# Will this change to a Trainium2 kernel pass its check?

The kernel runs 3 model parts in a row (siglip, confl, internlm) on the 8 cores of one Trainium2 chip. It is written with Tile and Bass and kept as a source tree under src/, which a build step joins into one file. The check builds it, runs it in the instruction-level simulator with the race detector on, and compares the outputs with a reference. The source before the change passes.

## The change

~~~diff
--- a/src/common/plan.py
+++ b/src/common/plan.py
@@ -14,7 +14,7 @@
 def tables():
     yield chain(0, 2176, ("ident", [128, 128], BF), ("sel", [128, 2, 32], BF), ("gsum", [128, 128], F), ("selg", [4, 128], BF), ("perm", [128, 128], BF),
                 ("fold", [128, 32], F), ("ident32", [128, 128], F), ("eps", [128, 4], F))
-    yield chain(2176, 11072, ("colS", [128, 18], BF), ("vecS", [128, 64], F), ("vecC", [128, 128], F),
+    yield chain(2176, 11072, ("colS", [128, 18], BF), ("colC", [128, 96], BF), ("vecS", [128, 64], F), ("vecC", [128, 96], F), ("taps", [128, 15], F),
                 ("brow", [4, 8, 288], BF), ("gout", [128, 2, 256], F), ("qkvb", [128, 6], F))
     yield chain(11072, 22528, ("xown", [128, 2, 288], F), ("xn0", [128, 288], BF), ("xn1", [128, 288], BF), ("tmp0", [128, 288], F), ("tmp1", [128, 288], F),
                 ("xt0", [128, 288], BF), ("xt1", [128, 288], BF), ("hsend0", [128, 288], BF), ("hsend1", [128, 288], BF), ("st", [128, 2, 6], F),
@@ -39,6 +39,6 @@
                 ("cw_pw1", [128, 2, 8, 128], BF), ("cw_pw2", [128, 1, 1024], BF), ("cw_f2up", [128, 8, 512], BF), ("cw_f2down", [128, 4, 1024], BF))
     yield chain(128480, 144864, ("iw_qkv", [128, 16, 512], BF))
     yield chain(175584, SLAB, ("kTc", [128, 128, 128], BF), ("ics", [128, 2, 64], BF))
-    yield chain(175584, SLAB, ("rowC", [1, 14336], BF))
     yield chain(55296, 67776, ("rowS", [1, 5632], BF))
+    yield chain(86272, 94880, ("rowT", [1, 1920], BF))
 
--- a/src/common/sems.py
+++ b/src/common/sems.py
@@ -1,6 +1,6 @@
 LOCAL = """up_pe up_act dn_pe dn_act dn_dve
 at_s at_m at_e at_p at_t at_c at_v at_x
-con_pool con_dve col_act fin fin1 fin2 res_in vec_in2 n1_dve n1_pe n1_evd n1_act qk_pe qk_dve qk_act v_pe v_act v_dve res_pe res_act
+con_pool con_dve col_act fin fin1 fin2 res_in vec_in2 vec_in3 n1_dve n1_pe n1_evd n1_act qk_pe qk_dve qk_act v_pe v_act v_dve res_pe res_act
 vec_in cst_dve cst_pool vec_pe vec_dve rot_pe rot_dve rot_act tab_pe tab_dve
 glu_pe glu_act glu_dve cv_pe cv_dve cv_tr cv_act
 sent kt_pe kt_act il_pe il_dve il_act fold_dve il_fold fold_pe fold_w hand_pe y_dve""".split()
--- a/src/common/vectors.py
+++ b/src/common/vectors.py
@@ -14,6 +14,16 @@
                 self.cuts.append((self.w, self.n + b * m + c, m // k, k))
                 self.w += 1
         self.n += n
+class Columns:
+    def __init__(self):
+        self.w, self.col, self.loads = 0, {}, []
+    def add(self, name, ap, k=1):
+        self.col[name] = self.w
+        self.loads.append((self.w, k, ap))
+        self.w += k
+def load_columns(eng, vec, tile, sem):
+    for lo, k, ap in vec.loads:
+        eng.dma_start(out=tile[:, lo : lo + k], in_=ap.rearrange("(p k) -> p k", k=k)).then_inc(sem, 16)
 def load(eng, vec, row, sem):
     for lo, n, ap in vec.loads:
         eng.dma_start(out=row[:, lo : lo + n], in_=ap.rearrange("(r n) -> r n", r=1)).then_inc(sem, 16)
--- a/src/confl/plan.py
+++ b/src/confl/plan.py
@@ -2,7 +2,7 @@
 (F1UP, F1DOWN, WQ, WK, WV, WO, COS, SIN, B_F1, B_O, PW1U, PW1G, PW2, B_PW2, F2UP, F2DOWN, B_F2, G_OUT, B_OUT) = range(13, 32)
 ROW = {"b_f1down": (B_F1, 2), "b_o": (B_O, 3), "b_pw2": (B_PW2, 4), "b_f2down": (B_F2, 5), "g_out": (G_OUT, 6), "b_out": (B_OUT, 7)}
 GAINS = ("g_f1", "g_a", "g_c", "g_f2")
-def vectors(vec, ins, pid):
+def vectors(vec, row, ins, pid):
     g = lambda n: ins[f"confl_{n}"]
     for n in GAINS + ("b_f1", "b_a", "b_c", "b_f2"):
         vec.add(n, g(n), 8)
@@ -12,7 +12,7 @@
         vec.add(n, g(n))
     for i, n in enumerate(("b_u", "b_gate")):
         vec.add(n, g("b_pw1")[bass.ds(pid * 128 + 1024 * i, 128)])
-    vec.add("taps", g("taps").rearrange("j c -> (j c)"), 1, 15)
+    row.add("taps", g("taps").rearrange("j c -> (j c)"), 1, 15)
 def rows(w, k):
     return w.rearrange("(p c) n -> p c n", c=k)
 def load(nc, a, stream, ins, pid):
--- a/src/internlm/plan.py
+++ b/src/internlm/plan.py
@@ -5,7 +5,8 @@
 VALS2 = W + 11
 KB, VB = 16, 32
 def vectors(vec, ins):
-    vec.add("ilm_g", ins["internlm_g_a"], 8, 2)
+    for t in range(2):
+        vec.add(f"ilm_g{t}", ins["internlm_g_a"][1024 * t : 1024 * t + 1024], 8)
 def keys(nc, a, stream, ins):
     src = ins["internlm_k_past"].rearrange("b k s e -> s (b k) e")
     for c in range(8):
--- a/src/schedule.py
+++ b/src/schedule.py
@@ -17,7 +17,7 @@
 TAIL = "hI it1 it2 rot vN snew qb qI sT im isum iP iPb idiag iPT hall1 ident ident32 ics iw_qkv kTc xown recv0 sel selg brow st mv tot nw gout gsum eps y1_0 y1_1"
 LAST = "vN idiag iPT vC0 vC1 mixI iw_o part0 recv0 perm y1_1 sel y2"
 LATER = "y2 mixI y1_0 hI it1 it2 rot vN snew qb qI sT im isum iP iPb idiag iPT".split()
-def prologue(nc, a, s, stream, ins, vs, vc):
+def prologue(nc, a, s, stream, ins, vs, vc, vt):
     splan.vectors(vs, ins)
     vectors.load(nc.scalar, vs, a["rowS"], s.vec_in)
     splan.load(nc, a, stream, ins)
@@ -25,12 +25,12 @@
     pid = nc.sync.partition_id()
     entry.residual_load(nc, a, s, ins, pid)
     splan.load_rest(nc, a, stream, ins)
-    cplan.vectors(vc, ins, pid)
+    cplan.load(nc, a, stream, ins, pid)
+    iplan.keys(nc, a, stream, ins)
+    cplan.vectors(vc, vt, ins, pid)
     iplan.vectors(vc, ins)
-    vectors.load(nc.sync, vc, a["rowC"], s.vec_in2)
-    cplan.load(nc, a, stream, ins, pid)
-    nc.sync.wait_ge(s.vec_pe, 3)
-    iplan.keys(nc, a, stream, ins)
+    vectors.load(nc.sync, vt, a["rowT"], s.vec_in3)
+    vectors.load_columns(nc.sync, vc, a["colC"], s.vec_in2)
     nc.tensor.wait_ge(s.con_dve, 1)
     ps = a.bank[7][:, 0 : vs.w]
     vectors.columns(nc, a, vs, a["rowS"], ps, (s.vec_in, 16 * len(vs.loads)), s.vec_pe, slice(0, 18))
@@ -45,7 +45,7 @@
     iplan.last(nc, a, stream, ins)
     nc.sync.wait_ge(s.gat[1], 96)
     iplan.values(nc, a, stream, ins, 1)
-def blocks(nc, a, s, stream, vs, vc, full):
+def blocks(nc, a, s, stream, vs, vc, vt, full):
     S, C = (lambda n: a["vecS"][:, vs.col[n] :]), (lambda n: a["vecC"][:, vc.col[n] :])
     C1 = lambda n: C(n)[:, 0:1]
     key = lambda c: keys.chunk(nc, a, s, stream, c, (4, 7))
@@ -53,7 +53,7 @@
     take = lambda h: chain.handover(nc, a, s, h, 1, 288, stream.at(splan.BD))
     go = lambda h, k, n: chain.settle(nc, a, s, h, k, C(f"g_{n}"), C(f"b_{n}"))
     g = vs.col["g_m"]
-    gains = [(vc.col[n], vc.col[n] + w) for n, w in (("g_f1", 32), ("ilm_g", 16), ("g_dw", 1))]
+    gains = [(vc.col[n], vc.col[n] + w) for n, w in (("g_f1", 32), ("ilm_g0", 16), ("g_dw", 1))]
     def finish():
         vectors.keep(nc, vs, a.bank[7][:, 0 : vs.w], a["vecS"], (s.vec_pe, 2), s.vec_dve, ((g, g + 9),))
         nc.scalar.wait_ge(s.vec_dve, 1)
@@ -61,15 +61,16 @@
     siglip.start(nc, a, s, stream, S("b_q"), finish)
     siglip.mixes(nc, a, s, stream, S("g_m"), S("b_m"))
     nc.tensor.wait_ge(s.at_x, 4)
-    vectors.columns(nc, a, vc, a["rowC"], a.f32(4, vc.w), (s.vec_in2, 16 * len(vc.loads)), s.vec_pe)
-    vectors.keep(nc, vc, a.f32(4, vc.w), a["vecC"], (s.vec_pe, 3), s.vec_dve, gains)
-    nc.scalar.wait_ge(s.vec_dve, 2)
-    nc.tensor.wait_ge(s.vec_dve, 2)
     key(0)
     up_bias = a["vecS"][:, vs.col["b_up"] : vs.col["b_up"] + 4], S("b_up_t")
     siglip.up(nc, a, s, stream, 0, up_bias)
     nc.tensor.wait_ge(s.kt_act, 2)
-    tables.expand(nc, a, s, stream, C("taps"))
+    vectors.columns(nc, a, vt, a["rowT"], a.f32(4, 15), (s.vec_in3, 16), s.vec_pe)
+    vectors.keep(nc, vt, a.f32(4, 15), a["taps"], (s.vec_pe, 3), s.vec_dve)
+    vectors.keep(nc, vc, a["colC"][:, 0 : vc.w], a["vecC"], (s.vec_in2, 16 * len(vc.loads)), s.vec_dve, gains)
+    nc.scalar.wait_ge(s.vec_dve, 3)
+    nc.tensor.wait_ge(s.vec_dve, 3)
+    tables.expand(nc, a, s, stream, a["taps"])
     siglip.down(nc, a, s, stream, 0)
     tables.turn(nc, a, s, stream)
     siglip.up(nc, a, s, stream, 1, up_bias)
@@ -103,9 +104,9 @@
     for h in range(2):
         conv.glu(nc, a, s, stream, h, 4, C1)
     nc.tensor.wait_ge(s.kt_act, 6)
-    iqkv.fold(nc, a, s, stream, C("ilm_g"), 0)
+    iqkv.fold(nc, a, s, stream, C("ilm_g0"), 0)
     conv.taps(nc, a, s)
-    iqkv.fold(nc, a, s, stream, C("ilm_g")[:, 8:], 1)
+    iqkv.fold(nc, a, s, stream, C("ilm_g1"), 1)
     warm(nc, a, 20, 2)
     conv.norm(nc, a, s, C1)
     for h in range(2):
@@ -149,12 +150,12 @@
     for table in plan.tables():
         a.place(table)
     s, stream = Sems(tc), Stream(tc)
-    vs, vc = vectors.Vectors(), vectors.Vectors()
+    vs, vc, vt = vectors.Vectors(), vectors.Columns(), vectors.Vectors()
     full = [nc.dram_tensor(f"full{i}", list(o.shape), BF) for i, o in enumerate(outs)]
     with tc.tile_critical(name="blocks", done={(s.fin, 1): a.listed(None, range(8), LATER) + [full[0][:, :]]}):
-        prologue(nc, a, s, stream, ins, vs, vc)
+        prologue(nc, a, s, stream, ins, vs, vc, vt)
         later_loads(nc, a, s, stream, ins)
-        blocks(nc, a, s, stream, vs, vc, full)
+        blocks(nc, a, s, stream, vs, vc, vt, full)
         for sem, n in ((s.gat[1], 96), (s.y_dve, 3), (s.yout0, 16 * 8), (s.il_dve, 1), (s.dn_act, 42), (s.dn_dve, 14), (s.up_act, 26), stream.at(iplan.ISIN)):
             nc.sync.wait_ge(sem, n)
         nc.sync.nop().then_inc(s.fin, 1)
~~~

## Review

The change replaces the row load of the conformer vectors, the taps excepted, with direct column loads and moves the conversion later in the block order. This read of src/schedule.py is to find out where prologue, later_loads and blocks place the waits on vec_pe, vec_dve and vec_in2.

~~~text
$ cat -n src/schedule.py | sed -n '1,80p'
1	from concourse import mybir
2	from src.common import consts, outputs, plan, vectors
3	from src.common.arena import Arena
4	from src.common.sems import Sems
5	from src.common.stream import Stream
6	from src.common.warm import warm
7	from src.confl import attn, chain, conv, ff, tables
8	from src.confl import plan as cplan
9	from src.confl import qkv as cqkv
10	from src.internlm import keys, mix, scores, spread
11	from src.internlm import plan as iplan
12	from src.internlm import qkv as iqkv
13	from src.siglip import entry
14	from src.siglip import layer as siglip
15	from src.siglip import plan as splan
16	BF = mybir.dt.bfloat16
17	TAIL = "hI it1 it2 rot vN snew qb qI sT im isum iP iPb idiag iPT hall1 ident ident32 ics iw_qkv kTc xown recv0 sel selg brow st mv tot nw gout gsum eps y1_0 y1_1"
18	LAST = "vN idiag iPT vC0 vC1 mixI iw_o part0 recv0 perm y1_1 sel y2"
19	LATER = "y2 mixI y1_0 hI it1 it2 rot vN snew qb qI sT im isum iP iPb idiag iPT".split()
20	def prologue(nc, a, s, stream, ins, vs, vc):
21	    splan.vectors(vs, ins)
22	    vectors.load(nc.scalar, vs, a["rowS"], s.vec_in)
23	    splan.load(nc, a, stream, ins)
24	    consts.make(nc, a, s)
25	    pid = nc.sync.partition_id()
26	    entry.residual_load(nc, a, s, ins, pid)
27	    splan.load_rest(nc, a, stream, ins)
28	    cplan.vectors(vc, ins, pid)
29	    iplan.vectors(vc, ins)
30	    vectors.load(nc.sync, vc, a["rowC"], s.vec_in2)
31	    cplan.load(nc, a, stream, ins, pid)
32	    nc.sync.wait_ge(s.vec_pe, 3)
33	    iplan.keys(nc, a, stream, ins)
34	    nc.tensor.wait_ge(s.con_dve, 1)
35	    ps = a.bank[7][:, 0 : vs.w]
36	    vectors.columns(nc, a, vs, a["rowS"], ps, (s.vec_in, 16 * len(vs.loads)), s.vec_pe, slice(0, 18))
37	    nc.scalar.wait_ge(s.vec_pe, 1)
38	    nc.scalar.copy(a["colS"][:, :], a.f32(7, 18)).then_inc(s.col_act, 1)
39	    nc.tensor.wait_ge(s.col_act, 1)
40	    vectors.columns(nc, a, vs, a["rowS"], ps, (s.vec_in, 16 * len(vs.loads)), s.vec_pe, slice(18, None))
41	def later_loads(nc, a, s, stream, ins):
42	    nc.sync.wait_ge(s.gat[1], 48)
43	    iplan.weights(nc, a, stream, ins)
44	    iplan.values(nc, a, stream, ins, 0)
45	    iplan.last(nc, a, stream, ins)
46	    nc.sync.wait_ge(s.gat[1], 96)
47	    iplan.values(nc, a, stream, ins, 1)
48	def blocks(nc, a, s, stream, vs, vc, full):
49	    S, C = (lambda n: a["vecS"][:, vs.col[n] :]), (lambda n: a["vecC"][:, vc.col[n] :])
50	    C1 = lambda n: C(n)[:, 0:1]
51	    key = lambda c: keys.chunk(nc, a, s, stream, c, (4, 7))
52	    got = lambda h, k, row, factor: chain.collect(nc, a, s, h, k, cplan.ROW[row][1], factor, stream.at(cplan.ROW[row][0]))
53	    take = lambda h: chain.handover(nc, a, s, h, 1, 288, stream.at(splan.BD))
54	    go = lambda h, k, n: chain.settle(nc, a, s, h, k, C(f"g_{n}"), C(f"b_{n}"))
55	    g = vs.col["g_m"]
56	    gains = [(vc.col[n], vc.col[n] + w) for n, w in (("g_f1", 32), ("ilm_g", 16), ("g_dw", 1))]
57	    def finish():
58	        vectors.keep(nc, vs, a.bank[7][:, 0 : vs.w], a["vecS"], (s.vec_pe, 2), s.vec_dve, ((g, g + 9),))
59	        nc.scalar.wait_ge(s.vec_dve, 1)
60	        nc.tensor.wait_ge(s.vec_dve, 1)
61	    siglip.start(nc, a, s, stream, S("b_q"), finish)
62	    siglip.mixes(nc, a, s, stream, S("g_m"), S("b_m"))
63	    nc.tensor.wait_ge(s.at_x, 4)
64	    vectors.columns(nc, a, vc, a["rowC"], a.f32(4, vc.w), (s.vec_in2, 16 * len(vc.loads)), s.vec_pe)
65	    vectors.keep(nc, vc, a.f32(4, vc.w), a["vecC"], (s.vec_pe, 3), s.vec_dve, gains)
66	    nc.scalar.wait_ge(s.vec_dve, 2)
67	    nc.tensor.wait_ge(s.vec_dve, 2)
68	    key(0)
69	    up_bias = a["vecS"][:, vs.col["b_up"] : vs.col["b_up"] + 4], S("b_up_t")
70	    siglip.up(nc, a, s, stream, 0, up_bias)
71	    nc.tensor.wait_ge(s.kt_act, 2)
72	    tables.expand(nc, a, s, stream, C("taps"))
73	    siglip.down(nc, a, s, stream, 0)
74	    tables.turn(nc, a, s, stream)
75	    siglip.up(nc, a, s, stream, 1, up_bias)
76	    take(0)
77	    siglip.down(nc, a, s, stream, 1, (lambda: go(0, 1, "f1"),))
78	    up1 = lambda h: ff.up(nc, a, s, stream, h, "f1", 10 + 4 * h, 2, C("b_f1up"), cplan.F1UP)
79	    down1 = lambda h, *hooks: ff.down(nc, a, s, stream, h, "f1", 10 + 4 * h, (24 + 4 * h, 18 + 4 * h, 6), cplan.F1DOWN, hooks)
80	    up1(0)
~~~

Lines 63 to 67 place the old conversion before key(0), and line 32 makes the sync queue wait for vec_pe 3 before the keys load. This read of src/common/plan.py is to find out the byte ranges around rowS, the new rowT at 86272, kTc, and the vecC chain.

~~~text
$ cat -n src/common/plan.py | sed -n '1,60p'
1	from concourse import mybir
2	BF, F = mybir.dt.bfloat16, mybir.dt.float32
3	SLAB = 208896
4	def chain(o, end, *items):
5	    out = {}
6	    for name, shape, dtype in items:
7	        n = 4 if dtype == F else 2
8	        for s in shape[1:]:
9	            n *= s
10	        out[name] = (o, shape, dtype)
11	        o += -(-n // 32) * 32
12	    assert o <= end, (items[0][0], o, end)
13	    return out
14	def tables():
15	    yield chain(0, 2176, ("ident", [128, 128], BF), ("sel", [128, 2, 32], BF), ("gsum", [128, 128], F), ("selg", [4, 128], BF), ("perm", [128, 128], BF),
16	                ("fold", [128, 32], F), ("ident32", [128, 128], F), ("eps", [128, 4], F))
17	    yield chain(2176, 11072, ("colS", [128, 18], BF), ("vecS", [128, 64], F), ("vecC", [128, 128], F),
18	                ("brow", [4, 8, 288], BF), ("gout", [128, 2, 256], F), ("qkvb", [128, 6], F))
19	    yield chain(11072, 22528, ("xown", [128, 2, 288], F), ("xn0", [128, 288], BF), ("xn1", [128, 288], BF), ("tmp0", [128, 288], F), ("tmp1", [128, 288], F),
20	                ("xt0", [128, 288], BF), ("xt1", [128, 288], BF), ("hsend0", [128, 288], BF), ("hsend1", [128, 288], BF), ("st", [128, 2, 6], F),
21	                ("mv", [128, 2, 2], F), ("tot", [128, 2, 4], F), ("nw", [128, 2, 2, 4], F), ("y0_0", [128, 288], BF), ("y0_1", [128, 288], BF), ("y1_0", [128, 256], BF), ("y1_1", [128, 256], BF), ("y2", [128, 256], BF))
22	    yield chain(22528, 55296, ("hall0", [128, 8, 288], BF), ("hall1", [128, 8, 288], BF), ("part0", [128, 2, 1152], BF), ("part1", [128, 2, 1152], BF),
23	                ("recv0", [128, 2, 1152], BF), ("recv1", [128, 2, 1152], BF), ("hid0", [128, 5, 256], BF), ("hid1", [128, 5, 256], BF))
24	    yield chain(22528, 50176, ("h1", [128, 9, 512], BF), ("xnat", [128, 4, 1152], BF), ("xn1_0", [128, 1152], BF), ("xn1_1", [128, 1152], BF),
25	                ("st1", [128, 4, 3, 6], F), ("mv1", [128, 4, 2], F), ("nx1", [128, 2, 2], F), ("nw1", [128, 2, 2, 2], F), ("x64", [64, 1152], BF))
26	    yield chain(55296, 67776, ("qT", [128, 2, 512], BF), ("kT", [128, 2, 512], BF), ("V", [128, 4, 144], BF), ("P", [128, 3, 512], BF),
27	                ("PT", [128, 2, 512], BF), ("mixT", [128, 2, 512], BF), ("sm", [128, 4, 4], F))
28	    yield chain(67776, 86272, ("cs", [128, 2, 4, 32], BF), ("cexp", [128, 8, 128], BF), ("cosT", [128, 512], BF), ("sinT", [128, 512], BF), ("swap", [128, 128], BF),
29	                ("diag", [128, 15, 128], BF), ("uT", [128, 526], BF), ("qraw", [128, 512], BF), ("kraw", [128, 512], BF), ("vraw", [128, 2, 256], BF), ("rt", [128, 2, 256], F),
30	                ("sig", [128, 2, 256], F), ("cst", [128, 4, 6], F), ("cmv", [128, 4, 2], F), ("csq", [128, 2, 4], F), ("ctot", [128, 2, 4], F), ("cstall", [128, 8, 8], F), ("cn", [128, 4, 128], BF))
31	    yield chain(67776, 86272, ("hI", [128, 8, 128], BF), ("it1", [128, 384], F), ("it2", [128, 384], F), ("rot", [128, 384], F), ("vN", [128, 128], BF),
32	                ("snew", [128, 2], F), ("qb", [128, 256], BF), ("qI", [128, 128, 2], BF), ("sT", [128, 256], F), ("im", [128, 4], F), ("isum", [128, 8], F),
33	                ("iP", [128, 2, 128], F), ("iPb", [128, 2, 128], BF), ("idiag", [128, 2, 128], BF), ("iPT", [128, 128, 2], BF), ("mixI", [128, 256], BF))
34	    yield chain(94880, 128480, ("sw_qkv", [128, 3, 9, 144], BF), ("sw_o", [72, 2, 1152], BF), ("sw_up", [128, 9, 538], BF), ("sw_down", [128, 5, 1152], BF))
35	    yield chain(86272, 102656, ("vC0", [128, 64, 128], BF))
36	    yield chain(102656, 110848, ("iw_o", [128, 2, 2048], BF))
37	    yield chain(112096, 128480, ("vC1", [128, 64, 128], BF))
38	    yield chain(128480, 175584, ("cw_f1up", [128, 8, 512], BF), ("cw_f1down", [128, 4, 1024], BF), ("cw_qkv", [128, 3, 8, 128], BF), ("cw_o", [128, 1, 1024], BF),
39	                ("cw_pw1", [128, 2, 8, 128], BF), ("cw_pw2", [128, 1, 1024], BF), ("cw_f2up", [128, 8, 512], BF), ("cw_f2down", [128, 4, 1024], BF))
40	    yield chain(128480, 144864, ("iw_qkv", [128, 16, 512], BF))
41	    yield chain(175584, SLAB, ("kTc", [128, 128, 128], BF), ("ics", [128, 2, 64], BF))
42	    yield chain(175584, SLAB, ("rowC", [1, 14336], BF))
43	    yield chain(55296, 67776, ("rowS", [1, 5632], BF))
~~~

The conversion helpers are named in the schedule but their bodies are still unread. This read of src/common/vectors.py is to find out how columns and keep wait, which semaphores they increment, and which fields of the vector object they use.

~~~text
$ cat -n src/common/vectors.py | sed -n '1,60p'
1	from concourse import mybir
2	from src.common.rsqrt import FACTOR
3	ALU = mybir.AluOpType
4	class Vectors:
5	    def __init__(self):
6	        self.n, self.w, self.col, self.loads, self.cuts = 0, 0, {}, [], []
7	    def add(self, name, ap, k=1, blocks=1):
8	        n = ap.shape[0]
9	        self.col[name] = self.w
10	        self.loads.append((self.n, n, ap))
11	        for b in range(blocks):
12	            m = n // blocks
13	            for c in range(k):
14	                self.cuts.append((self.w, self.n + b * m + c, m // k, k))
15	                self.w += 1
16	        self.n += n
17	def load(eng, vec, row, sem):
18	    for lo, n, ap in vec.loads:
19	        eng.dma_start(out=row[:, lo : lo + n], in_=ap.rearrange("(r n) -> r n", r=1)).then_inc(sem, 16)
20	def columns(nc, a, vec, row, ps, loaded, sem, part=slice(None)):
21	    t, one = nc.tensor, a["ident"][0:1, 0:1]
22	    if not part.start:
23	        t.matmul(ps, a["ident"][:, :], a["sel"][:, 0, 16:17].broadcast_to([128, vec.w]), start=True, stop=True, skip_group_check=True)
24	    t.wait_ge(*loaded)
25	    for w, lo, n, k in vec.cuts[part]:
26	        x = t.matmul(ps[0:n, w : w + 1], row[:, lo : lo + (n - 1) * k + 1 : k], one, start=True, stop=True, skip_group_check=True)
27	    x.then_inc(sem, 1)
28	def keep(nc, vec, ps, out, ready, sem, gains=()):
29	    v = nc.vector
30	    v.wait_ge(*ready)
31	    x = v.tensor_copy(out[:, 0 : vec.w], ps)
32	    v.drain()
33	    for lo, hi in gains:
34	        x = v.tensor_scalar(out[:, lo:hi], out[:, lo:hi], FACTOR, None, ALU.mult)
35	    x.then_inc(sem, 1)
~~~

The diff puts rowT at 86272, where vC0 starts in line 35 of src/common/plan.py, and the lines of vectors.py show keep and columns bumping their semaphores by 1. Open hazards: vC0 overwriting rowT, bank 4 reuse, vec_dve counts, sync queue blocking, colC shapes and width. Which sizes does src/confl/plan.py add?

~~~text
$ cat -n src/confl/plan.py | sed -n '1,60p'
1	from concourse import bass
2	(F1UP, F1DOWN, WQ, WK, WV, WO, COS, SIN, B_F1, B_O, PW1U, PW1G, PW2, B_PW2, F2UP, F2DOWN, B_F2, G_OUT, B_OUT) = range(13, 32)
3	ROW = {"b_f1down": (B_F1, 2), "b_o": (B_O, 3), "b_pw2": (B_PW2, 4), "b_f2down": (B_F2, 5), "g_out": (G_OUT, 6), "b_out": (B_OUT, 7)}
4	GAINS = ("g_f1", "g_a", "g_c", "g_f2")
5	def vectors(vec, ins, pid):
6	    g = lambda n: ins[f"confl_{n}"]
7	    for n in GAINS + ("b_f1", "b_a", "b_c", "b_f2"):
8	        vec.add(n, g(n), 8)
9	    for n in ("b_f1up", "b_f2up"):
10	        vec.add(n, g(n), 4)
11	    for n in ("b_q", "b_k", "b_v", "g_dw", "b_dw"):
12	        vec.add(n, g(n))
13	    for i, n in enumerate(("b_u", "b_gate")):
14	        vec.add(n, g("b_pw1")[bass.ds(pid * 128 + 1024 * i, 128)])
15	    vec.add("taps", g("taps").rearrange("j c -> (j c)"), 1, 15)
16	def rows(w, k):
17	    return w.rearrange("(p c) n -> p c n", c=k)
18	def load(nc, a, stream, ins, pid):
19	    g = lambda n: ins[f"confl_{n}"]
20	    put = lambda i, out, in_: stream.load(nc.sync, i, out, in_)
21	    row = lambda n: put(ROW[n][0], a["brow"][:, ROW[n][1], 0:256], g(n).rearrange("(g w) -> g w", g=4))
22	    put(F1UP, a["cw_f1up"][:, :, :], rows(g("w_f1up"), 8))
23	    put(F1DOWN, a["cw_f1down"][:, :, :], rows(g("w_f1down"), 4))
24	    for i, n in enumerate("qkv"):
25	        put(WQ + i, a["cw_qkv"][:, i, :, :], rows(g(f"w_{n}"), 8))
26	    put(WO, a["cw_o"][:, :, :], rows(g("w_o"), 1))
27	    for i, n in enumerate(("cos", "sin")):
28	        put(COS + i, a["cs"][:, i, :, :], g(n).rearrange("(p t) e -> p t e", t=4))
29	    row("b_f1down")
30	    row("b_o")
31	    for i in range(2):
32	        put(PW1U + i, a["cw_pw1"][:, i, :, :], rows(g("w_pw1"), 8)[:, :, bass.ds(pid * 128 + 1024 * i, 128)])
33	    put(PW2, a["cw_pw2"][:, :, :], rows(g("w_pw2"), 1))
34	    row("b_pw2")
35	    put(F2UP, a["cw_f2up"][:, :, :], rows(g("w_f2up"), 8))
36	    put(F2DOWN, a["cw_f2down"][:, :, :], rows(g("w_f2down"), 4))
37	    for n in ("b_f2down", "g_out", "b_out"):
38	        row(n)
~~~

The key loads lose their wait on vec_pe 3 under the change. This read of src/internlm/plan.py is to find out what keys, weights, values and last load, and into which tiles.

~~~text
$ cat -n src/internlm/plan.py | sed -n '1,60p'
1	KEYS = 32
2	W = KEYS + 8
3	VALS = W + 6
4	WO, ICOS, ISIN = range(W + 8, W + 11)
5	VALS2 = W + 11
6	KB, VB = 16, 32
7	def vectors(vec, ins):
8	    vec.add("ilm_g", ins["internlm_g_a"], 8, 2)
9	def keys(nc, a, stream, ins):
10	    src = ins["internlm_k_past"].rearrange("b k s e -> s (b k) e")
11	    for c in range(8):
12	        stream.load(nc.sync, KEYS + c, a["kTc"][:, KB * c : KB * c + KB, :], src[:, KB * c : KB * c + KB, :])
13	def values(nc, a, stream, ins, part):
14	    src = ins["internlm_v_past"].rearrange("b k s e -> s (b k) e")
15	    for c in range(2):
16	        lo = 64 * part + VB * c
17	        stream.load(nc.sync, (VALS2 if part else VALS) + c, a[f"vC{part}"][:, VB * c : VB * c + VB, :], src[:, lo : lo + VB, :])
18	def weights(nc, a, stream, ins):
19	    lo, i = 0, W
20	    for n in ("w_q", "w_k", "w_v"):
21	        w = ins[f"internlm_{n}"]
22	        for t in range(2):
23	            out = a["iw_qkv"][:, 8 * t : 8 * t + 8, lo : lo + w.shape[1]]
24	            stream.load(nc.sync, i, out, w[1024 * t : 1024 * t + 1024, :].rearrange("(p c) n -> p c n", c=8))
25	            i += 1
26	        lo += w.shape[1]
27	def last(nc, a, stream, ins):
28	    stream.load(nc.sync, WO, a["iw_o"][:, :, :], ins["internlm_w_o"].rearrange("(g p) n -> p g n", p=128))
29	    for i, n in ((ICOS, "cos"), (ISIN, "sin")):
30	        stream.load(nc.sync, i, a["ics"][:, i - ICOS, :], ins[f"internlm_{n}"].broadcast_to([128, 64]))
~~~

The widths sum to 64+8+5+2+16 = 95 of 96 columns. Bank 4 is used by key chunks and by the moved taps columns. This read of src/internlm/keys.py is to find out which banks chunk 0 writes, which engine empties them, and whether kt_act 2 covers both.

~~~text
$ cat -n src/internlm/keys.py | sed -n '1,50p'
1	from src.internlm import plan
2	GROUP = 8
3	def chunk(nc, a, s, stream, c, banks):
4	    t = nc.tensor
5	    t.wait_ge(*stream.at(plan.KEYS + c))
6	    for i in range(2):
7	        ps, n = a.b16(banks[i]), 2 * c + i
8	        if n > 1:
9	            t.wait_ge(s.kt_act, n - 1)
10	        for b in range(GROUP):
11	            x = t.transpose(ps[:, b * 128 : b * 128 + 128], a["kTc"][:, GROUP * n + b, :], a["ident"][:, :])
12	        x.then_inc(s.kt_pe, 1)
13	        nc.scalar.wait_ge(s.kt_pe, n + 1)
14	        nc.scalar.copy(a["kTc"][:, GROUP * n : GROUP * n + GROUP, :].rearrange("p b s -> p (b s)"), ps).then_inc(s.kt_act, 1)
~~~

The moved conversion stands after siglip.up of half 0. This read of src/siglip/layer.py is to find out which modules start, mixes, up and down use.

~~~text
$ cat -n src/siglip/layer.py | sed -n '1,80p'
1	from concourse import mybir
2	from src.common import attention, exchange, mlp, own
3	from src.siglip import entry, plan, qkv
4	from src.siglip.config import D, DH, FF, K, W
5	ACT = mybir.ActivationFunctionType
6	def start(nc, a, s, stream, rows, finish):
7	    qkv.fold(nc, a, s, stream)
8	    entry.residual(nc, a, s)
9	    for pair in range(2):
10	        for j in range(2):
11	            entry.statistics(nc, a, 2 * pair + j, stream.at(plan.X0 + 2 * pair + j))
12	        entry.normalize(nc, a, s, pair)
13	        if pair == 0:
14	            qkv.scale(nc, a, s)
15	        for j in range(2):
16	            entry.turn(nc, a, s, 2 * pair + j)
17	            entry.keep(nc, a, s, 2 * pair + j)
18	        if pair == 0:
19	            finish()
20	            qkv.biases(nc, a, s, rows)
21	        qkv.keys(nc, a, s, pair)
22	    qkv.keep(nc, a, s)
23	    qkv.values(nc, a, s)
24	def mixes(nc, a, s, stream, gain, bias_m):
25	    q = lambda hd, t: a["qT"][0:DH, hd, t * 128 : t * 128 + 128]
26	    k = lambda hd: a["kT"][0:DH, hd, :]
27	    v = lambda c, hd: a["V"][:, c, hd * DH : hd * DH + DH]
28	    mix = lambda hd, h: a["mixT"][0:DH, hd, h * 256 : h * 256 + 256]
29	    bias = lambda hd: a["qkvb"][0:DH, 4 + hd : 5 + hd]
30	    nc.tensor.wait_ge(s.qk_dve, 2)
31	    nc.tensor.wait_ge(s.qk_act, 2)
32	    nc.tensor.wait_ge(s.v_act, 2)
33	    nc.tensor.wait_ge(s.v_dve, 2)
34	    nc.gpsimd.wait_ge(s.v_pe, 4)
35	    exchange.credit(nc, s, s.free, *(a[n][:] for n in ("recv0", "recv1", "hall0", "hall1")))
36	    nc.gpsimd.wait_ge(s.free, exchange.ARRIVE)
37	    hooks = {5: lambda: project(nc, a, s, stream, 0), 8: lambda: collect(nc, a, s, stream, 0)}
38	    nc.vector.wait_ge(s.res_act, 2)
39	    attention.run(nc, a, s, 0, q, k, v, mix, bias, DH, 0, hooks)
40	    project(nc, a, s, stream, 1, lambda: spread(nc, a, s, 0, gain, bias_m))
41	    collect(nc, a, s, stream, 1)
42	    spread(nc, a, s, 1, gain, bias_m)
43	def project(nc, a, s, stream, h, *hooks):
44	    lhs = lambda m, u: a["mixT"][0:DH, m, h * 256 + u * 128 : h * 256 + u * 128 + 128]
45	    ready = [(s.at_x, 2 * h + 1), (s.at_x, 2 * h + 2)]
46	    mlp.down(nc, a, s, h, (6 * h, 3 * h, 3 * h), D, lhs, [DH, DH], a["sw_o"], ready, stream.at(plan.WO), True, hooks)
47	    exchange.scatter(nc, s, a[f"recv{h}"][:, :, :], a[f"part{h}"][:, :, :], s.sct[h])
48	def spread(nc, a, s, h, gain, bias):
49	    own.average(nc, a, s, h, 0, a["eps"][:, 0:2])
50	    own.normalize(nc, a, s, h, 0, W, gain, bias)
51	    nc.gpsimd.wait_ge(s.own_dve[h], 2)
52	    exchange.gather(nc, s, a[f"hall{h}"][:, :, 0:W], a[f"hsend{h}"][:, 0:W], s.gat[h])
53	def up(nc, a, s, stream, h, bias):
54	    cols = a["sw_up"][:, :, 0:512].rearrange("p c (q m) -> p c m q", m=4)
55	    w = lambda c, m: cols[:, c, m, :] if m < 4 else a["sw_up"][:, c, 512:538]
56	    mlp.up(nc, a, s, h, 5 * h, K, w, FF, ACT.Gelu_apprx_tanh, lambda m: bias[0][:, m : m + 1] if m < 4 else bias[1][:, 0:1], 1, stream.at(plan.UP))
57	def down(nc, a, s, stream, h, hooks=()):
58	    lhs = lambda m, u: a[f"hid{h}"][0 : FF[m], m, u * 128 : u * 128 + 128]
59	    ready = [(s.up_act, 5 * h + m + 1) for m in range(5)]
60	    nc.tensor.wait_ge(*stream.at(plan.DOWN_T))
61	    mlp.down(nc, a, s, h, (12 + 6 * h, 6 + 6 * h, 6), D, lhs, FF, a["sw_down"], ready, stream.at(plan.DOWN), False, hooks)
62	    exchange.scatter(nc, s, a[f"recv{h}"][:, :, :], a[f"part{h}"][:, :, :], s.sct[h])
63	def collect(nc, a, s, stream, h):
64	    own.total(nc, a, s, h, 0, W, a["brow"][:, 0, 0:W], stream.at(plan.BO))
65	    own.update(nc, a, s, h, 0, W)
~~~

The rest of the block order, with the later readers of vecC, is not yet read. This read of src/schedule.py is to find out which later calls take C(...) slices and where gat is waited for.

~~~text
$ cat -n src/schedule.py | sed -n '80,159p'
80	    up1(0)
81	    take(1)
82	    down1(0, lambda: go(1, 1, "f1"))
83	    ff.send(nc, a, s, 0)
84	    up1(1)
85	    got(0, 2, "b_f1down", 0.5)
86	    down1(1, lambda: go(0, 2, "a"))
87	    ff.send(nc, a, s, 1)
88	    cqkv.project(nc, a, s, stream, 0, 3, (26, 6), C1, lambda: got(1, 2, "b_f1down", 0.5))
89	    go(1, 2, "a")
90	    cqkv.rotate(nc, a, s, 0)
91	    warm(nc, a, 16, 4)
92	    cqkv.project(nc, a, s, stream, 1, 3, (26, 6), C1)
93	    warm(nc, a, 10, 4)
94	    cqkv.rotate(nc, a, s, 1)
95	    nc.gpsimd.wait_ge(s.gat[1], 48)
96	    for h in range(2):
97	        outputs.send(nc, s, full[0], a[f"y0_{h}"][:, :], h, s.yout0)
98	    attn.run(nc, a, s, stream, 8, 4, (32, 26, 6), lambda h: got(h, 3, "b_o", 1.0), lambda h: go(h, 3, "c"))
99	    key(1)
100	    key(2)
101	    nc.tensor.wait_ge(s.dn_act, 30)
102	    nc.tensor.wait_ge(s.dn_dve, 10)
103	    for h in range(2):
104	        conv.glu(nc, a, s, stream, h, 4, C1)
105	    nc.tensor.wait_ge(s.kt_act, 6)
106	    iqkv.fold(nc, a, s, stream, C("ilm_g"), 0)
107	    conv.taps(nc, a, s)
108	    iqkv.fold(nc, a, s, stream, C("ilm_g")[:, 8:], 1)
109	    warm(nc, a, 20, 2)
110	    conv.norm(nc, a, s, C1)
111	    for h in range(2):
112	        conv.project(nc, a, s, stream, h, (40 + 4 * h, 30 + 2 * h, 10 + 2 * h))
113	    nc.tensor.wait_ge(s.cv_dve, 4)
114	    for j, h in enumerate((1, 0)):
115	        key(3 + 2 * j)
116	        got(h, 4, "b_pw2", 1.0)
117	        go(h, 4, "f2")
118	        key(4 + 2 * j)
119	    key(7)
120	    up2 = lambda j, h: ff.up(nc, a, s, stream, h, "f2", 18 + 4 * j, 5, C("b_f2up"), cplan.F2UP)
121	    down2 = lambda j, h, *hooks: ff.down(nc, a, s, stream, h, "f2", 18 + 4 * j, (48 + 4 * j, 34 + 4 * j, 14), cplan.F2DOWN, hooks)
122	    up2(0, 1)
123	    down2(0, 1)
124	    ff.send(nc, a, s, 1)
125	    up2(1, 0)
126	    got(1, 5, "b_f2down", 0.5)
127	    def last_norm():
128	        chain.mean(nc, a, s, 1, 5)
129	        chain.final(nc, a, s, 1, 5)
130	    down2(1, 0, last_norm)
131	    spread.run(nc, a, s, 3, 11)
132	    ff.send(nc, a, s, 0)
133	    nc.gpsimd.wait_ge(s.gat[1], 96)
134	def tail(nc, a, s, stream, full):
135	    got = lambda: chain.collect(nc, a, s, 0, 5, cplan.ROW["b_f2down"][1], 0.5, stream.at(cplan.B_F2))
136	    outputs.send(nc, s, full[1], a["y1_1"][:, :], 1, s.yout1)
137	    iqkv.project(nc, a, s, 6, got)
138	    chain.mean(nc, a, s, 0, 5)
139	    iqkv.rotate(nc, a, s, stream)
140	    chain.final(nc, a, s, 0, 5)
141	    nc.gpsimd.wait_ge(s.y_dve, 4)
142	    outputs.send(nc, s, full[1], a["y1_0"][:, :], 0, s.yout1)
143	    scores.cached(nc, a, s)
144	    scores.softmax(nc, a, s)
145	def run(tc, ins, outs):
146	    nc = tc.nc
147	    ins = {n: t[(slice(None),) * len(t.shape)] for n, t in ins.items()}
148	    a = Arena(nc, plan.SLAB)
149	    for table in plan.tables():
150	        a.place(table)
151	    s, stream = Sems(tc), Stream(tc)
152	    vs, vc = vectors.Vectors(), vectors.Vectors()
153	    full = [nc.dram_tensor(f"full{i}", list(o.shape), BF) for i, o in enumerate(outs)]
154	    with tc.tile_critical(name="blocks", done={(s.fin, 1): a.listed(None, range(8), LATER) + [full[0][:, :]]}):
155	        prologue(nc, a, s, stream, ins, vs, vc)
156	        later_loads(nc, a, s, stream, ins)
157	        blocks(nc, a, s, stream, vs, vc, full)
158	        for sem, n in ((s.gat[1], 96), (s.y_dve, 3), (s.yout0, 16 * 8), (s.il_dve, 1), (s.dn_act, 42), (s.dn_dve, 14), (s.up_act, 26), stream.at(iplan.ISIN)):
159	            nc.sync.wait_ge(sem, n)
~~~

The taps columns and chunk use bank 4. Still open: bank 4 during siglip.up, vC0 over rowT, DMA shapes. Which banks and waits does src/common/mlp.py give for up and down?

~~~text
$ cat -n src/common/mlp.py | sed -n '1,60p'
1	from concourse import mybir
2	from src.common import tokens
3	from src.common.exchange import ARRIVE
4	ACT = mybir.ActivationFunctionType
5	def up(nc, a, s, h, n, K, w, sizes, func, bias, arrived, loaded):
6	    t, hall, hid = nc.tensor, a[f"hall{h}"], a[f"hid{h}"]
7	    t.wait_ge(s.gat[h], ARRIVE * arrived)
8	    t.wait_ge(*loaded)
9	    for m, rows in enumerate(sizes):
10	        ps = a.f32((n + m) % 2, 256)
11	        if n + m > 1:
12	            t.wait_ge(s.up_act, n + m - 1)
13	        for c in range(K):
14	            i = t.matmul(ps[0:rows, :], w(c, m), tokens.half(hall, c), start=c == 0, stop=c == K - 1)
15	        i.then_inc(s.up_pe, 1)
16	        nc.scalar.wait_ge(s.up_pe, n + m + 1)
17	        nc.scalar.activation(hid[0:rows, m, :], ps[0:rows, :], func, bias=bias(m)[0:rows, 0:1]).then_inc(s.up_act, 1)
18	def pieces(D):
19	    return [(u, lo, min(512, D - lo)) for u in range(2) for lo in range(0, D, 512)]
20	def down(nc, a, s, h, n, D, lhs, sizes, w, ready, loaded, both, hooks=()):
21	    t, part, hooks = nc.tensor, a[f"part{h}"], dict(enumerate(hooks))
22	    t.wait_ge(*loaded)
23	    t.wait_ge(s.dn_act, n[1])
24	    t.wait_ge(s.dn_dve, n[2])
25	    for q, (u, lo, cols) in enumerate(pieces(D)):
26	        ps, dve = a.f32(2 + q % 2, cols), both and q % 2
27	        if q > 1:
28	            t.wait_ge(*((s.dn_dve, n[2] + q // 2) if dve else (s.dn_act, n[1] + (q // 2 if both else q - 1))))
29	        for m, rows in enumerate(sizes):
30	            if q == 0 or (u == 1 and lo == 0):
31	                t.wait_ge(*ready[m] if q == 0 else ready[-1])
32	            i = t.matmul(ps, lhs(m, u), w[0:rows, m, lo : lo + cols], start=m == 0, stop=m == len(sizes) - 1)
33	        i.then_inc(s.dn_pe, 1)
34	        eng = nc.vector if dve else nc.scalar
35	        eng.wait_ge(s.dn_pe, n[0] + q + 1)
36	        out = part[:, u, lo : lo + cols]
37	        (eng.tensor_copy(out, ps) if dve else eng.copy(out, ps)).then_inc(s.dn_dve if dve else s.dn_act, 1)
38	        hooks.get(q, lambda: None)()
39	    p = len(pieces(D))
40	    nc.gpsimd.wait_ge(s.dn_act, n[1] + (p // 2 if both else p))
41	    nc.gpsimd.wait_ge(s.dn_dve, n[2] + (p // 2 if both else 0))
~~~

siglip.up uses banks 0 and 1 and down banks 2 and 3, so the taps columns do not meet them. A new hazard: key(0) writes banks 4 and 7 without the old wait on vec_dve 2. Which banks does src/common/own.py fill, and which engine reads them?

~~~text
$ cat -n src/common/own.py | sed -n '1,80p'
1	from concourse import mybir
2	from src.common.exchange import ARRIVE
3	from src.common.rsqrt import rsqrt
4	ALU = mybir.AluOpType
5	BANK = 5
6	def total(nc, a, s, h, k, W, bias, *loaded):
7	    t, ps, recv, sel = nc.tensor, a.f32(BANK + h, W), a[f"recv{h}"], a["sel"]
8	    t.wait_ge(s.own_dve[h], 2 * k)
9	    for load in loaded:
10	        t.wait_ge(*load)
11	    t.matmul(ps[:, :], a["selg"][:, :], bias, start=True, stop=False, skip_group_check=True)
12	    t.wait_ge(s.sct[h], ARRIVE * (k + 1))
13	    for u in range(2):
14	        for g in range(4):
15	            i = t.matmul(ps[32 * g : 32 * g + 32, :], sel[:, u, :], recv[:, u, g * W : g * W + W], start=False, stop=u == 1, skip_group_check=True)
16	    i.then_inc(s.own_pe[h], 1)
17	def update(nc, a, s, h, k, W, factor=1.0):
18	    v, x = nc.vector, a["xown"][:, h, 0:W]
19	    v.wait_ge(s.own_pe[h], 2 * k + 1)
20	    v.scalar_tensor_tensor(x, a.f32(BANK + h, W), factor, x, ALU.mult, ALU.add)
21	    v.drain()
22	    rows(nc, a, s, h, W)
23	def rows(nc, a, s, h, W):
24	    v, st, mv = nc.vector, a["st"][:, h, :], a["mv"][:, h, :]
25	    v.bn_stats(st, a["xown"][:, h, 0:W])
26	    v.drain()
27	    v.bn_aggr(mv, st)
28	    v.drain()
29	    v.scalar_tensor_tensor(mv[:, 1:2], mv[:, 0:1], mv[:, 0:1], mv[:, 1:2], ALU.mult, ALU.add).then_inc(s.own_dve[h], 1)
30	def average(nc, a, s, h, k, eps):
31	    t, ps = nc.tensor, a.f32(BANK + h, 2)
32	    t.wait_ge(s.own_dve[h], 2 * k + 1)
33	    t.matmul(ps, a["ident32"][:, :], eps, start=True, stop=False)
34	    t.matmul(ps, a["gsum"][:, :], a["mv"][:, h, :], start=False, stop=True).then_inc(s.own_pe[h], 1)
35	def moments(nc, a, s, h, k):
36	    v, ps, tot = nc.vector, a.f32(BANK + h, 2), a["tot"][:, h, :]
37	    v.wait_ge(s.own_pe[h], 2 * k + 2)
38	    v.tensor_copy(tot[:, 0:2], ps)
39	    v.drain()
40	    v.scalar_tensor_tensor(tot[:, 2:3], tot[:, 0:1], tot[:, 0:1], tot[:, 1:2], ALU.mult, ALU.subtract)
41	    rsqrt(v, tot[:, 2:3], a["nw"][:, h, :, 0:1])
42	    v.drain()
43	def normalize(nc, a, s, h, k, W, gain, bias):
44	    v, xn, tmp, hs, K = nc.vector, a[f"xn{h}"], a[f"tmp{h}"], a[f"hsend{h}"], W // 32
45	    moments(nc, a, s, h, k)
46	    v.tensor_scalar(xn[:, 0:W], a["xown"][:, h, 0:W], a["tot"][:, h, 0:1], a["nw"][:, h, 0, 0:1], ALU.subtract, ALU.mult)
47	    v.drain()
48	    turned = a[f"xt{h}"][:, 0:W]
49	    v.transpose(turned.rearrange("p (c t) -> p c t", c=K), xn[:, 0:W].rearrange("p (q c) -> p c q", c=K))
50	    v.drain()
51	    view = lambda t: t[:, 0:W].rearrange("p (c t) -> p c t", c=K)
52	    col = lambda c: c[:, 0:K].unsqueeze(2).broadcast_to([128, K, 32])
53	    v.tensor_tensor(view(tmp), view(turned), col(gain), ALU.mult)
54	    v.drain()
55	    v.tensor_tensor(view(hs), view(tmp), col(bias), ALU.add).then_inc(s.own_dve[h], 1)
~~~

In src/schedule.py the wait on at_x 4 is the last one left ahead of the call of key(0), which writes banks 4 and 7 once its keys are loaded. This read of src/common/attention.py is to find out which banks the attention uses, who reads them, and what at_x counts.

~~~text
$ cat -n src/common/attention.py | sed -n '1,80p'
1	from concourse import mybir
2	ALU = mybir.AluOpType
3	ACT = mybir.ActivationFunctionType
4	AX = mybir.AxisListType
5	COMBOS = 8
6	PV = ((2, 3), (4, 7))
7	def score(nc, a, s, n, i, q, k):
8	    if n + i > 1:
9	        nc.tensor.wait_ge(s.at_e, n + i - 1)
10	    nc.tensor.matmul(a.f32(i % 2), q(i % 2, i // 2), k(i % 2), start=True, stop=True).then_inc(s.at_s, 1)
11	def peak(nc, a, s, n, i):
12	    nc.vector.wait_ge(s.at_s, n + i + 1)
13	    nc.vector.tensor_reduce(a["sm"][:, i % 4, 0:1], a.f32(i % 2), AX.X, ALU.max, negate=True).then_inc(s.at_m, 1)
14	def power(nc, a, s, n, i):
15	    sm = a["sm"][:, i % 4, :]
16	    nc.scalar.wait_ge(s.at_m, n + i + 1)
17	    if n + i > 2:
18	        nc.scalar.wait_ge(s.at_t, n + i - 2)
19	    nc.scalar.activation(a["P"][:, i % 3, :], a.f32(i % 2), ACT.Exp, bias=sm[:, 0:1], accum_out=sm[:, 1:2]).then_inc(s.at_e, 1)
20	def scale(nc, a, s, n, i):
21	    v, sm, P = nc.vector, a["sm"][:, i % 4, :], a["P"][:, i % 3, :]
22	    v.wait_ge(s.at_e, n + i + 1)
23	    v.reciprocal(sm[:, 2:3], sm[:, 1:2])
24	    v.drain()
25	    v.tensor_scalar(P, P, sm[:, 2:3], None, ALU.mult).then_inc(s.at_p, 1)
26	def turn(nc, a, s, n, i):
27	    t, P, ps = nc.tensor, a["P"][:, i % 3, :], a.f32(5 + i % 2)
28	    t.wait_ge(s.at_p, n + i + 1)
29	    if n + i > 1:
30	        t.wait_ge(s.at_c, n + i - 1)
31	    for c in range(4):
32	        x = t.matmul(ps[:, c * 128 : c * 128 + 128], P[:, c * 128 : c * 128 + 128], a["ident"][:, :], start=True, stop=True, skip_group_check=True)
33	    x.then_inc(s.at_t, 1)
34	def keep(nc, a, s, n, i):
35	    nc.scalar.wait_ge(s.at_t, n + i + 1)
36	    if n + i > 1:
37	        nc.scalar.wait_ge(s.at_v, n + i - 1)
38	    nc.scalar.copy(a["PT"][:, i % 2, :], a.f32(5 + i % 2)).then_inc(s.at_c, 1)
39	def region(a, i, dh, rows):
40	    lo = rows * (i % 2)
41	    return a.bank[PV[i // 4][i % 2]][lo : lo + dh, 0:256]
42	def weigh(nc, a, s, n, i, v, dh, rows):
43	    nc.tensor.wait_ge(s.at_c, n + i + 1)
44	    c0 = (i // 2 % 2) * 128
45	    po = region(a, i, dh, rows)[:, c0 : c0 + 128]
46	    for c in range(4):
47	        x = nc.tensor.matmul(po, v(c, i % 2), a["PT"][:, i % 2, c * 128 : c * 128 + 128], start=c == 0, stop=c == 3, skip_group_check=True)
48	    x.then_inc(s.at_v, 1)
49	def out(nc, a, s, n, i, mix, bias, dh, rows):
50	    nc.vector.wait_ge(s.at_v, n + i + 1)
51	    nc.vector.tensor_scalar(mix(i % 2, i // 4), region(a, i, dh, rows), bias(i % 2), None, ALU.add).then_inc(s.at_x, 1)
52	def run(nc, a, s, n, q, k, v, mix, bias, dh, rows, hooks):
53	    score(nc, a, s, n, 0, q, k)
54	    peak(nc, a, s, n, 0)
55	    power(nc, a, s, n, 0)
56	    score(nc, a, s, n, 1, q, k)
57	    peak(nc, a, s, n, 1)
58	    for i in range(COMBOS + 1):
59	        if i < COMBOS:
60	            if i + 1 < COMBOS:
61	                power(nc, a, s, n, i + 1)
62	            scale(nc, a, s, n, i)
63	            if i + 2 < COMBOS:
64	                score(nc, a, s, n, i + 2, q, k)
65	                peak(nc, a, s, n, i + 2)
66	            turn(nc, a, s, n, i)
67	            keep(nc, a, s, n, i)
68	        if i:
69	            weigh(nc, a, s, n, i - 1, v, dh, rows)
70	            if (i - 1) % 4 > 1:
71	                out(nc, a, s, n, i - 1, mix, bias, dh, rows)
72	        hooks.get(i, lambda: None)()
~~~

key(0) is closed: at_x 4 follows the last vector reads of banks 4 and 7, own.py uses banks 5 and 6. Sync loads vC0 over rowT after gat[1] 48. This read of src/common/exchange.py is to find out what gather adds to gat, what ARRIVE is, and which event makes gat[1] reach 48.

~~~text
$ cat -n src/common/exchange.py | sed -n '1,70p'
1	ARRIVE = 16
2	def gather(nc, s, out, src, sem):
3	    return nc.gpsimd.remote_dma_broadcast_einops(out, src, remote_sem=sem, local_sem=s.sent, repeat="R p f -> S p R f")
4	def scatter(nc, s, out, src, sem):
5	    return nc.gpsimd.remote_dma_broadcast_einops(out, src, remote_sem=sem, local_sem=s.sent, rearrange="R (S i) u f -> S (R i) u f")
6	def credit(nc, s, sem, *bufs):
7	    i = nc.gpsimd.remote_sem_update_broadcast(sem, s.sent, release=list(bufs))
8	    assert i.ins.remote_sem_inc() == ARRIVE, i.ins.remote_sem_inc()
~~~

gat[1] 48 needs a third gather. Open: whether small column DMAs are refused, and the widths in ins, both likely harmless. Does the changed kernel pass the check?

## Verdict

1. The change loads the conformer vectors straight into colC, loads the taps as a row into the new rowT, and moves the conversion, now in two keeps, from before key(0) to after siglip.up(0).
2. Bank 4: key(0) loses the wait on vec_dve 2. at_x 4 (attention.py line 51) follows the last attention reads of banks 4 and 7; own.py uses banks 5 and 6, mlp.py banks 0 to 3. The taps columns follow kt_act 2, and later tensor work follows vec_dve 3. Closed.
3. kTc: rowC is gone, so the keys need no vec_pe 3.
4. rowT spans 86272 to 86272+3840 = 90112, below sw_qkv at 94880. vC0 overwrites it after gat[1] 48, a third gather, issued after the vector keep that follows the taps columns. Likely closed.
5. Counts: one taps load gives 16; colC holds 8+2+5+2+2 = 19 loads. vec_dve rises 1, 2, 3 on the vector engine.
6. Width: 64+8+5+2+16 = 95 of 96. The gains of ilm_g0 and ilm_g1 are adjacent. keep drains after each copy.
7. Waits: tensor issues the columns before waiting for vec_dve 3; sync issues the loads before gat[1]. No cycle was seen.
8. Weighing most, and open: refusal of the one-element columns, or a coarse race check. The runs are contiguous, so acceptance is likely.

Forecast: passes.

## The check

~~~text
tile_stack_siglip_confl_internlm.py: 37 modules, 1320 lines
Relative error of output 0 in the simulator: 3.739e-03
Relative error of output 1 in the simulator: 5.089e-03
Relative error of output 2 in the simulator: 6.544e-03
1 passed
~~~

## What the pass rests on

The check passed with relative errors 3.739e-03, 5.089e-03 and 6.544e-03, so the changed kernel passes and the one-element column loads were accepted. The waits on kt_act 2 and at_x 4 are repeated through up_act in mlp.py line 12 and ready in layer.py line 45. Does colC fail once keep waits for vec_pe 3 in place of vec_in2?

The wait of the second keep on vec_in2, 16 times the number of loads, orders the 19 column loads, issued on the sync queue, before the vector copy of colC into vecC. For colC the matmuls on the tensor engine are gone, so this wait guards the copy directly. With vec_pe 3 in its place the copy waits for the taps columns on the tensor engine, which waited for vec_in3 and not for vec_in2. The column loads then have no order with the copy, and the race detector should report colC, even where the bytes have likely arrived in time.

~~~diff
--- a/src/schedule.py
+++ b/src/schedule.py
@@ -67,7 +67,7 @@
     nc.tensor.wait_ge(s.kt_act, 2)
     vectors.columns(nc, a, vt, a["rowT"], a.f32(4, 15), (s.vec_in3, 16), s.vec_pe)
     vectors.keep(nc, vt, a.f32(4, 15), a["taps"], (s.vec_pe, 3), s.vec_dve)
-    vectors.keep(nc, vc, a["colC"][:, 0 : vc.w], a["vecC"], (s.vec_in2, 16 * len(vc.loads)), s.vec_dve, gains)
+    vectors.keep(nc, vc, a["colC"][:, 0 : vc.w], a["vecC"], (s.vec_pe, 3), s.vec_dve, gains)
     nc.scalar.wait_ge(s.vec_dve, 3)
     nc.tensor.wait_ge(s.vec_dve, 3)
     tables.expand(nc, a, s, stream, a["taps"])
~~~

Data race: the simulator should stop with a RaceCondition between a sync-queue DMA write of colC and the vector engine's tensor_copy that reads colC into vecC, at vectors.py line 41 or nearby.

~~~text
tile_stack_siglip_confl_internlm.py: 37 modules, 1320 lines
E   concourse.bass_interp.WorkerRaceCondition: Worker process crashed during simulation: 1 (exit code 1), 2 (exit code 1), 3 (exit code 1), 4 (exit code 1), 5 (exit code 1), 6 (exit code 1), 7 (exit code 1), 8 (exit code 1)
E   Worker 1 raised bass_rust.RaceCondition: Single-core race (core 0)
E   READ(timed_kernel/colC_103) without proper synchronization with prior op WRITE(timed_kernel/colC_103) that updates vec_in2 to 16, but this READ only waited on vec_in2 >= 0. The prior op is SDMA packets on HWDGE queue of SP (qSPDynamicHW) engines 0,1,2,3,4,5,6,7,8,9,10,11,12,13,14,15 (#45 on engine 0).
E   Prior Instruction I-309 :  SP DMACopy out=[dt.bfloat16@timed_kernel/colC_103_set:[[96, 128], [1, 8]]] in=[dt.bfloat16@confl_g_f1_set:[[8, 128], [1, 8]]] queue=qSPDynamicHW mode=Copy oob_is_err=True cce_op=AluOpType.bypass single_packet=False ant_dge_precooked=True  update:S[vec_in2]+=16 layer=timed_kernel
E   Current Instruction I-1252 : DVE TensorCopy wait:S[vec_pe]>=3 out=[dt.float32@timed_kernel/vecC_105_set:[[96, 128], [1, 95]]] in=[dt.bfloat16@timed_kernel/colC_103_set:[[96, 128], [1, 95]]]  layer=timed_kernel
E   Prior WRITE AP: PhysicalAccessPattern(ap=[[96, 128], [1, 8]], offset=0, dtype=dt.bfloat16, dynamic_ap_info=None, memref='timed_kernel/colC_103', memsetref='timed_kernel/colC_103_set', shape_register=None, bass_ap=None)
E   Current READ AP: PhysicalAccessPattern(ap=[[96, 128], [1, 95]], offset=0, dtype=dt.bfloat16, dynamic_ap_info=None, memref='timed_kernel/colC_103', memsetref='timed_kernel/colC_103_set', shape_register=None, bass_ap=None)
E   Shadow view of prior WRITE:563
E   Shadow view of current READ:822
E   Prior Instruction Traceback:
E     File "test_sim_stack_siglip_confl_internlm.py", line 1161, in test_tile_stack_siglip_confl_internlm
E       _rtest()
E     File "test_sim_stack_siglip_confl_internlm.py", line 867, in test_tile_stack_siglip_confl_internlm
E       _ret = tile_stack_siglip_confl_internlm_kernel(tc, ins, outs)
E     File "src/main.py:6, in tile_stack_siglip_confl_internlm_kernel
E       schedule__run(tc, ins, outs)
E     File "src/schedule.py:156, in schedule__run
E       schedule__prologue(nc, a, s, stream, ins, vs, vc, vt)
E     File "src/schedule.py:33, in schedule__prologue
E       common_vectors__load_columns(nc.sync, vc, a["colC"], s.vec_in2)
E     File "src/common/vectors.py:26, in common_vectors__load_columns
E       eng.dma_start(out=tile[:, lo : lo + k], in_=ap.rearrange("(p k) -> p k", k=k)).then_inc(sem, 16)
E   Current Instruction Traceback:
E     File "test_sim_stack_siglip_confl_internlm.py", line 1161, in test_tile_stack_siglip_confl_internlm
E       _rtest()
E     File "test_sim_stack_siglip_confl_internlm.py", line 867, in test_tile_stack_siglip_confl_internlm
E       _ret = tile_stack_siglip_confl_internlm_kernel(tc, ins, outs)
E     File "src/main.py:6, in tile_stack_siglip_confl_internlm_kernel
E       schedule__run(tc, ins, outs)
E     File "src/schedule.py:158, in schedule__run
E       schedule__blocks(nc, a, s, stream, vs, vc, vt, full)
E     File "src/schedule.py:70, in schedule__blocks
E       common_vectors__keep(nc, vc, a["colC"][:, 0 : vc.w], a["vecC"], (s.vec_pe, 3), s.vec_dve, gains)
E     File "src/common/vectors.py:41, in common_vectors__keep
E       x = v.tensor_copy(out[:, 0 : vec.w], ps)
E   caused by RuntimeError: in instruction I-1252: OpDebugInfo(OpDebugInfoData { op_name: None, tensorizer_id: None, filename: Some("tile_stack_siglip_confl_internlm.py"), lineno: Some(214), bass_funcname: Some("common_vectors__keep"), kernel_name: Some("test_tile_stack_siglip_confl_internlm:timed_kernel"), 
E   (The other workers' errors are in this exception's `raised`, and on stderr.)
1 failed
~~~

## Why

The sync queue fills colC with column loads that each add 16 to vec_in2, and the second of the two moved keep calls (src/schedule.py) makes the vector engine wait for 16 times the number of those loads before it copies colC into vecC. The changed kernel passed with that wait. With vec_pe 3 in its place, worker 1 raised RaceCondition: the TensorCopy read colC with vec_in2 waited on only to 0, against the DMA of confl_g_f1 that raises it to 16. The runs do not isolate the reuse of bank 4, the later load of vC0 over rowT, or the dropped vec_pe 3 wait before the keys. In both passing versions the engine that first read the vectors loaded on vec_in2 had waited for the full count of their loads; with vec_pe 3 waited for instead, that read raced.

Read before the verdict: src/schedule.py:1-80, src/common/plan.py:1-60, src/common/vectors.py:1-60, src/confl/plan.py:1-60, src/internlm/plan.py:1-60, src/internlm/keys.py:1-50, src/siglip/layer.py:1-80, src/schedule.py:80-159, src/common/mlp.py:1-60, src/common/own.py:1-80, src/common/attention.py:1-80, src/common/exchange.py:1-70.
